# Will this change to a Trainium2 kernel pass its check?

The kernel runs 3 model parts in a row (ditl, mixerb, mamba370) on the 8 cores of one Trainium2 chip. It is written with Tile and Bass and kept as a source tree under src/, which a build step joins into one file. The check builds it, runs it in the instruction-level simulator with the race detector on, and compares the outputs with a reference. The source before the change passes.

## The change

~~~diff
--- a/src/common/memory_map.py
+++ b/src/common/memory_map.py
@@ -76,8 +76,10 @@
     _x = _put(f"x{_i}", [128, 1024], BF16, "boot", "norm1", at=110_208 if _i == 0 else None)
 _put("xh", [128, 4, 1024], BF16, "norm1", "norm1")
 _put("hT", [128, 8, 512], BF16, "norm1", "qkv")
-WORK = _put("qz", [128, 2, 512], BF16, "boot", "attn") - 2048
-_put("kz", [128, 2, 512], BF16, "boot", "attn")
+WORK = _put("qz_b", [128, 2, 256], BF16, "boot", "attn") - 1024
+_put("qz_a", [128, 2, 256], BF16, "boot", "attn")
+for _n in "01":
+    _put("kz_" + _n, [128, 512], BF16, "boot", "attn")
 _put("val", [128, 4, 2, 66], BF16, "boot", "attn")
 for _i in range(2):
     _put(f"probT_{_i}", [128, 4, 256], BF16, "attn", "attn")
--- a/src/ditl/attention.py
+++ b/src/ditl/attention.py
@@ -10,24 +10,26 @@
     sb, pe, act, dve = prog.sb, prog.pe, prog.act, prog.dve
     with prog.section("attention") as sec:
         a = Attention(prog, sec)
-        a.scores(0, 1)
-        v = [qkv.values(prog, sec, j) for j in (0, 1)]
-        a.scores(2, 3)
-        v.append(qkv.values(prog, sec, 2))
+        a.scores(0, 1, 2)
+        v = [qkv.values(prog, sec, 0)]
+        a.scores(3)
         a.rows(0)
-        v.append(qkv.values(prog, sec, 3))
+        v.append(qkv.values(prog, sec, 1))
         a.exponentials(0)
         a.rows(1)
-        rest = mod.rest(prog, sec)
-        a.ready = qkv.copy_values(prog, v[-1])
+        v.append(qkv.values(prog, sec, 2))
+        first = qkv.copy_values(prog, 0, v[1])
         a.exponentials(1)
-        a.scores(4, 5)
-        a.lent = own.turn(prog, sec, a.filled[1])
+        v.append(qkv.values(prog, sec, 3))
+        a.ready = qkv.copy_values(prog, 1, v[3])
+        rest = mod.rest(prog, sec, first)
         a.values(0, rest)
         a.values(1)
         a.scale("b")
+        a.scores(4, 5)
+        a.turn("b")
+        a.lent = own.turn(prog, sec, a.filled[1])
         a.scores(6, 7)
-        a.turn("b")
         for group in (2, 3):
             a.rows(group)
             a.exponentials(group)
@@ -35,22 +37,22 @@
             a.values(group)
         a.scale("a")
         a.turn("a")
-        sec.hold(pe, sb("qz"), sb("kz"), sb("val"), sb("ident"), sb("neg_max"), *prog.both("probT"), *prog.both("mix"))
-        sec.hold(act, sb("qz"), *prog.both("probT"), *prog.banks.pairs)
-        sec.hold(dve, sb("stat2"), sb("neg_max"), *prog.both("mix"), *prog.banks.pairs)
+        sec.hold(pe, sb("qz_b"), sb("qz_a"), *prog.both("kz"), sb("val"), sb("ident"), sb("neg_max"), *prog.both("probT"), *prog.both("mix"))
+        sec.hold(act, sb("qz_b"), sb("qz_a"), *prog.both("probT"), *prog.banks.pairs)
+        sec.hold(dve, sb("stat2"), sb("neg_max"), sb("val"), *prog.both("mix"), *prog.banks.pairs)
 class Attention:
     def __init__(self, prog, sec):
         self.prog, self.sec = prog, sec
         self.max, self.filled, self.exped, self.valued, self.scaled, self.sent = {}, {}, {}, {}, {}, {}
         self.tiles = 0
-    def cols(self, group):
-        return slice(HALF, 2 * HALF) if group < 2 else slice(0, HALF)
+    def queries(self, group):
+        return self.prog.sb("qz_b" if group < 2 else "qz_a")[:, group % 2, :]
     def scores(self, *units):
         prog, nc, sb, pe, dve = self.prog, self.prog.nc, self.prog.sb, self.prog.pe, self.prog.dve
         for u in units:
             (qt, head), out = UNITS[u], prog.banks.f32(S_BANKS[u % 3])
             pe.after(self.max.get(u - 3), self.filled.get((u - 3) // 2), self.lent if u == 6 else None)
-            m = pe.up(nc.tensor.matmul(out, sb("qz")[:, head, qt * 128 : (qt + 1) * 128], sb("kz")[:, head, :], start=True, stop=True))
+            m = pe.up(nc.tensor.matmul(out, self.queries(u // 2)[:, qt % 2 * 128 : (qt % 2 + 1) * 128], sb(f"kz_{head}")[:], start=True, stop=True))
             dve.after(m)
             self.max[u] = dve.up(nc.vector.tensor_reduce(sb("neg_max")[:, u : u + 1], out, X, ALU.max, negate=True))
     def rows(self, group):
@@ -61,7 +63,7 @@
             u = 2 * group + i
             inst = nc.tensor.matmul(bank[at : at + 1, i * 128 : (i + 1) * 128], sb("neg_max")[:, u : u + 1], sb("ident")[:], start=True, stop=True)
         act.after(pe.up(inst))
-        self.filled[group] = act.up(nc.scalar.copy(sb("qz")[at : at + 1, group % 2, self.cols(group)], bank[at : at + 1, 0:HALF]))
+        self.filled[group] = act.up(nc.scalar.copy(self.queries(group)[at : at + 1, :], bank[at : at + 1, 0:HALF]))
     def exponentials(self, group):
         prog, nc, sb, pe, act, head = self.prog, self.prog.nc, self.prog.sb, self.prog.pe, self.prog.act, group % 2
         prob = sb(f"probT_{head}")
@@ -73,7 +75,7 @@
             pe.after(self.exped.get(n - 3))
             for i in range(2):
                 kt = 2 * pair + i
-                inst = nc.tensor.matmul(out[:, i * HALF : (i + 1) * HALF], sb("kz")[:, head, kt * 128 : (kt + 1) * 128], sb("qz")[:, head, self.cols(group)],
+                inst = nc.tensor.matmul(out[:, i * HALF : (i + 1) * HALF], sb(f"kz_{head}")[:, kt * 128 : (kt + 1) * 128], self.queries(group),
                                         start=True, stop=True)
             act.after(pe.up(inst), self.valued.get(group - 2))
             self.exped[n] = act.up(nc.scalar.activation(prob[:, 2 * pair : 2 * pair + 2, :].rearrange("p k q -> p (k q)"), out, ACTF.Exp))
--- a/src/ditl/mod.py
+++ b/src/ditl/mod.py
@@ -2,7 +2,7 @@
 from src.common import idle
 ALU, X = mybir.AluOpType, mybir.AxisListType.X
 BANK, COND_BANK = 6, 4
-REST_BANK = 7
+REST_BANK = 6
 FIRST = {"a": 0, "b": 16}
 def project(prog, sec):
     nc, sb, pe, act = prog.nc, prog.sb, prog.pe, prog.act
@@ -23,8 +23,9 @@
     m = act.up(nc.scalar.copy(mine[:], ps[:, 0 : mine.shape[1]]))
     sec.free(m, mine, prog.banks.pair(BANK // 2))
     idle.table(prog, "exp")
-def rest(prog, sec):
+def rest(prog, sec, free):
     nc, sb = prog.nc, prog.sb
+    prog.pe.after(free)
     w, cond, mine, ps = sb("w_mod_b"), sb("cond"), sb("mod_mine_b"), prog.banks.f32(REST_BANK)
     for g in range(mine.shape[1]):
         inst = nc.tensor.matmul(ps[:, g : g + 1], w[:, g * 128 : (g + 1) * 128], cond[:], start=True, stop=True)
--- a/src/ditl/qkv.py
+++ b/src/ditl/qkv.py
@@ -3,7 +3,7 @@
 from src.ditl.mod import add_up, view
 from src.ditl.config import B_K, B_Q, FT, HALF, QK_SCALE, SCALE1, SHIFT1
 ALU, ACTF = mybir.AluOpType, mybir.ActivationFunctionType
-Q_BANK, K_BANK, V_BANK = 4, 7, 6
+Q_BANK, K_BANK, V_BANKS = 4, 3, (6, 7)
 WARM_BANK = 5
 ON_ACT = (2, 3, 7)
 HEADS = (slice(0, 64), slice(64, 128))
@@ -41,40 +41,46 @@
         place(prog, sec, q, k, mq)
 def place(prog, sec, q, k, ready):
     nc, sb, act, dve = prog.nc, prog.sb, prog.act, prog.dve
-    qz, kz, col, eighth = sb("qz"), sb("kz"), sb("col_a"), sb("b_q8")
+    kz, col, eighth = prog.both("kz"), sb("col_a"), sb("b_q8")
     act.after(act.up(nc.scalar.activation(eighth[:], col[:, B_Q : B_Q + 1], ACTF.Copy, scale=QK_SCALE)), ready)
     dve.after(ready)
-    for head, rows in enumerate(HEADS):
-        m_k = act.up(nc.scalar.activation(kz[rows, head, :], k[rows, :], ACTF.Identity, bias=col[rows, B_K : B_K + 1]))
-        m_q = dve.up(nc.vector.tensor_scalar(qz[rows, head, HALF:], q[rows, HALF:], col[rows, B_Q : B_Q + 1], QK_SCALE, ALU.add, ALU.mult))
+    def query(half, head):
+        rows, cols = HEADS[head], slice(HALF, 2 * HALF) if half == "b" else slice(0, HALF)
+        return act.up(nc.scalar.activation(sb("qz_" + half)[rows, head, :], q[rows, cols], ACTF.Identity, bias=eighth[rows, :], scale=QK_SCALE))
+    low, high = HEADS
+    sec.free(act.up(nc.scalar.activation(kz[0][low, :], k[low, :], ACTF.Identity, bias=col[low, B_K : B_K + 1])), kz[0])
+    m_q = dve.up(nc.vector.tensor_scalar(sb("qz_b")[low, 0, :], q[low, HALF:], col[low, B_Q : B_Q + 1], QK_SCALE, ALU.add, ALU.mult))
+    sec.free(m_q, sb("qz_b"))
+    m_k = dve.up(nc.vector.tensor_scalar(kz[1][high, :], k[high, :], col[high, B_K : B_K + 1], None, ALU.add))
+    sec.free(m_k, kz[1])
+    sec.free(query("b", 1), sb("qz_b"))
     act.after(m_q)
-    for head, rows in enumerate(HEADS):
-        m = act.up(nc.scalar.activation(qz[rows, head, 0:HALF], q[rows, 0:HALF], ACTF.Identity, bias=eighth[rows, :], scale=QK_SCALE))
-    sec.free(m_k, kz, prog.banks.pair(K_BANK // 2))
-    sec.free(m_q, qz)
-    sec.free(m, qz, prog.banks.pair(Q_BANK // 2), eighth)
-    for lane, mark in ((act, m), (dve, m_q)):
-        sec.free(mark, sb("mod"), col)
+    query("a", 0)
+    m = query("a", 1)
+    sec.free(m, sb("qz_a"))
+    sec.hold(dve, prog.banks.pair(K_BANK // 2), col, sb("mod"))
+    sec.hold(act, prog.banks.pair(Q_BANK // 2), prog.banks.pair(K_BANK // 2), eighth, sb("mod"), col)
 def values(prog, sec, j):
     nc, sb, pe = prog.nc, prog.sb, prog.pe
-    hT, out = sb("hT"), prog.banks.f32(V_BANK)[:, j * 128 : (j + 1) * 128]
+    hT, out = sb("hT"), prog.banks.f32(V_BANKS[j // 2])[:, j % 2 * 128 : (j % 2 + 1) * 128]
     nc.tensor.matmul(out, sb("ones_row")[0:1, 0:128], sb("b_v")[:], start=True, stop=False)
     for ft in range(FT):
         inst = nc.tensor.matmul(out, hT[:, ft, j * 128 : (j + 1) * 128], sb("w_v")[:, ft, :], start=False, stop=ft == FT - 1)
     m = pe.up(inst)
-    sec.free(m, hT, sb("w_v"), sb("b_v"), sb("ones_row"), prog.banks.pair(V_BANK // 2))
+    sec.free(m, hT, sb("w_v"), sb("b_v"), sb("ones_row"))
     return m
-def copy_values(prog, ready):
-    dst, src = prog.sb("val")[:, :, :, 0:64], prog.banks.f32(V_BANK).rearrange("p (j h e) -> p j h e", j=4, h=2)
+def copy_values(prog, i, ready):
+    dst, src = prog.sb("val")[:, 2 * i : 2 * i + 2, :, 0:64], prog.banks.f32(V_BANKS[i])[:, 0:256].rearrange("p (j h e) -> p j h e", j=2, h=2)
     prog.dve.after(ready)
     return prog.dve.up(prog.nc.vector.tensor_copy(dst, src))
 def frame(prog):
-    nc, pool, qz, kz, val = prog.nc, prog.pool, prog.sb("qz"), prog.sb("kz"), prog.sb("val")
+    nc, sb, pool, kz, val = prog.nc, prog.sb, prog.pool, prog.both("kz"), prog.sb("val")
     with prog.section("frame") as sec:
         for head, rows in enumerate(reversed(HEADS)):
-            nc.gpsimd.memset(qz[rows, head, :], 0.0)
-            pool.after(pool.up(nc.gpsimd.memset(kz[rows, head, :], 0.0)))
-            nc.gpsimd.memset(kz[rows.start : rows.start + 1, head, :], 1.0)
+            for half in "ba":
+                nc.gpsimd.memset(sb("qz_" + half)[rows, head, :], 0.0)
+            pool.after(pool.up(nc.gpsimd.memset(kz[head][rows, :], 0.0)))
+            nc.gpsimd.memset(kz[head][rows.start : rows.start + 1, :], 1.0)
         m = pool.up(nc.gpsimd.memset(val[:, :, :, 64:65], 1.0))
-        sec.free(m, qz, kz, val)
+        sec.free(m, sb("qz_b"), sb("qz_a"), *kz, val)
 
~~~

## Review

The change splits qz and kz into four tiles, moves the score order, the V banks and the REST bank. The question here: what do the sections, after, up, hold and banks of src/ditl/attention.py look like before the change?

~~~text
$ cat -n src/ditl/attention.py | sed -n '1,80p'
1	from concourse import mybir
2	from src.ditl import mod, own, qkv
3	from src.ditl.config import HALF, ROW_AT
4	ALU, ACTF = mybir.AluOpType, mybir.ActivationFunctionType
5	X = mybir.AxisListType.X
6	UNITS = [(qt, head) for half in (1, 0) for head in (0, 1) for qt in (2 * half, 2 * half + 1)]
7	S_BANKS, ST_BANKS, O_BANKS = (0, 1, 2), (3, 4, 5), (6, 7)
8	TURN_AT = 256
9	def attend(prog):
10	    sb, pe, act, dve = prog.sb, prog.pe, prog.act, prog.dve
11	    with prog.section("attention") as sec:
12	        a = Attention(prog, sec)
13	        a.scores(0, 1)
14	        v = [qkv.values(prog, sec, j) for j in (0, 1)]
15	        a.scores(2, 3)
16	        v.append(qkv.values(prog, sec, 2))
17	        a.rows(0)
18	        v.append(qkv.values(prog, sec, 3))
19	        a.exponentials(0)
20	        a.rows(1)
21	        rest = mod.rest(prog, sec)
22	        a.ready = qkv.copy_values(prog, v[-1])
23	        a.exponentials(1)
24	        a.scores(4, 5)
25	        a.lent = own.turn(prog, sec, a.filled[1])
26	        a.values(0, rest)
27	        a.values(1)
28	        a.scale("b")
29	        a.scores(6, 7)
30	        a.turn("b")
31	        for group in (2, 3):
32	            a.rows(group)
33	            a.exponentials(group)
34	        for group in (2, 3):
35	            a.values(group)
36	        a.scale("a")
37	        a.turn("a")
38	        sec.hold(pe, sb("qz"), sb("kz"), sb("val"), sb("ident"), sb("neg_max"), *prog.both("probT"), *prog.both("mix"))
39	        sec.hold(act, sb("qz"), *prog.both("probT"), *prog.banks.pairs)
40	        sec.hold(dve, sb("stat2"), sb("neg_max"), *prog.both("mix"), *prog.banks.pairs)
41	class Attention:
42	    def __init__(self, prog, sec):
43	        self.prog, self.sec = prog, sec
44	        self.max, self.filled, self.exped, self.valued, self.scaled, self.sent = {}, {}, {}, {}, {}, {}
45	        self.tiles = 0
46	    def cols(self, group):
47	        return slice(HALF, 2 * HALF) if group < 2 else slice(0, HALF)
48	    def scores(self, *units):
49	        prog, nc, sb, pe, dve = self.prog, self.prog.nc, self.prog.sb, self.prog.pe, self.prog.dve
50	        for u in units:
51	            (qt, head), out = UNITS[u], prog.banks.f32(S_BANKS[u % 3])
52	            pe.after(self.max.get(u - 3), self.filled.get((u - 3) // 2), self.lent if u == 6 else None)
53	            m = pe.up(nc.tensor.matmul(out, sb("qz")[:, head, qt * 128 : (qt + 1) * 128], sb("kz")[:, head, :], start=True, stop=True))
54	            dve.after(m)
55	            self.max[u] = dve.up(nc.vector.tensor_reduce(sb("neg_max")[:, u : u + 1], out, X, ALU.max, negate=True))
56	    def rows(self, group):
57	        prog, nc, sb, pe, act = self.prog, self.prog.nc, self.prog.sb, self.prog.pe, self.prog.act
58	        at, bank = ROW_AT[group % 2], prog.banks.f32(S_BANKS[(2 * group + 1) % 3])
59	        pe.after(self.max[2 * group + 1])
60	        for i in range(2):
61	            u = 2 * group + i
62	            inst = nc.tensor.matmul(bank[at : at + 1, i * 128 : (i + 1) * 128], sb("neg_max")[:, u : u + 1], sb("ident")[:], start=True, stop=True)
63	        act.after(pe.up(inst))
64	        self.filled[group] = act.up(nc.scalar.copy(sb("qz")[at : at + 1, group % 2, self.cols(group)], bank[at : at + 1, 0:HALF]))
65	    def exponentials(self, group):
66	        prog, nc, sb, pe, act, head = self.prog, self.prog.nc, self.prog.sb, self.prog.pe, self.prog.act, group % 2
67	        prob = sb(f"probT_{head}")
68	        pe.after(self.filled[group])
69	        for pair in range(2):
70	            n = self.tiles
71	            self.tiles += 1
72	            out = prog.banks.f32(ST_BANKS[n % 3])
73	            pe.after(self.exped.get(n - 3))
74	            for i in range(2):
75	                kt = 2 * pair + i
76	                inst = nc.tensor.matmul(out[:, i * HALF : (i + 1) * HALF], sb("kz")[:, head, kt * 128 : (kt + 1) * 128], sb("qz")[:, head, self.cols(group)],
77	                                        start=True, stop=True)
78	            act.after(pe.up(inst), self.valued.get(group - 2))
79	            self.exped[n] = act.up(nc.scalar.activation(prob[:, 2 * pair : 2 * pair + 2, :].rearrange("p k q -> p (k q)"), out, ACTF.Exp))
80	    def values(self, group, *free):
~~~

The question here: what do values, scale and turn wait for, and which banks do they write?

~~~text
$ cat -n src/ditl/attention.py | sed -n '80,140p'
80	    def values(self, group, *free):
81	        prog, nc, sb, pe, head = self.prog, self.prog.nc, self.prog.sb, self.prog.pe, group % 2
82	        prob = sb(f"probT_{head}")
83	        pe.after(self.exped[2 * group + 1], self.ready, *free)
84	        for i in range(2):
85	            pe.after(self.sent.get(i) if group == 2 else None)
86	            out = prog.banks.f32(O_BANKS[i])[:, head * 66 : head * 66 + 65]
87	            for kt in range(4):
88	                inst = nc.tensor.matmul(out, prob[:, kt, i * 128 : (i + 1) * 128], sb("val")[:, kt, head, 0:65], start=kt == 0, stop=kt == 3)
89	        self.valued[group] = pe.up(inst)
90	    def scale(self, half):
91	        prog, nc, sb, dve = self.prog, self.prog.nc, self.prog.sb, self.prog.dve
92	        dve.after(self.valued[1 if half == "b" else 3])
93	        for i in range(2):
94	            out = prog.banks.f32(O_BANKS[i])[:, 0:132].rearrange("p (h e) -> p h e", h=2)
95	            inv = sb("stat2")[:, 2 * i : 2 * i + 2]
96	            dve.after(dve.up(nc.vector.reciprocal(inv, out[:, :, 64])))
97	            self.scaled[i] = dve.up(nc.vector.tensor_tensor(sb(f"mix_{i}")[:].rearrange("p (h e) -> p h e", h=2), out[:, :, 0:64],
98	                                                            inv.unsqueeze(2).to_broadcast([128, 2, 64]), ALU.mult))
99	    def turn(self, half):
100	        prog, nc, sb, pe, dve = self.prog, self.prog.nc, self.prog.sb, self.prog.pe, self.prog.dve
101	        dest = sb("mixT_" + half)
102	        for i in range(2):
103	            out = prog.banks.b16(O_BANKS[i])[:, 2 * TURN_AT : 2 * TURN_AT + 128]
104	            pe.after(self.scaled[i])
105	            dve.after(pe.up(nc.tensor.transpose(out, sb(f"mix_{i}")[:], sb("ident")[:])))
106	            self.sent[i] = dve.up(nc.vector.tensor_copy(dest[:, 4 * i : 4 * i + 4, :].rearrange("p r t -> p (r t)"), out))
107	        self.sec.free(self.sent[1], dest)
~~~

attention calls qkv.values and copy_values. The question here: how does src/ditl/qkv.py use its banks, and what does each section free or hold before the change?

~~~text
$ cat -n src/ditl/qkv.py | sed -n '1,80p'
1	from concourse import mybir
2	from src.common import idle
3	from src.ditl.mod import add_up, view
4	from src.ditl.config import B_K, B_Q, FT, HALF, QK_SCALE, SCALE1, SHIFT1
5	ALU, ACTF = mybir.AluOpType, mybir.ActivationFunctionType
6	Q_BANK, K_BANK, V_BANK = 4, 7, 6
7	WARM_BANK = 5
8	ON_ACT = (2, 3, 7)
9	HEADS = (slice(0, 64), slice(64, 128))
10	def project(prog):
11	    nc, sb, banks = prog.nc, prog.sb, prog.banks
12	    pe, act, dve = prog.pe, prog.act, prog.dve
13	    hT, mod, col = sb("hT"), view(prog), sb("col_a")
14	    with prog.section("qkv") as sec:
15	        ready = add_up(prog, sec, "a")
16	        act.after(ready)
17	        dve.after(ready)
18	        made = []
19	        for ft in range(FT):
20	            src = banks.b16(ft // 2)[:, ft % 2 * 512 : (ft % 2 + 1) * 512]
21	            scale, shift = mod[:, SCALE1, ft : ft + 1], mod[:, SHIFT1, ft : ft + 1]
22	            if ft in ON_ACT:
23	                act.after(made[6] if ft == 7 else None)
24	                made.append(act.up(nc.scalar.activation(hT[:, ft, :], src, ACTF.Identity, bias=shift, scale=scale)))
25	            else:
26	                made.append(dve.up(nc.vector.tensor_scalar(hT[:, ft, :], src, scale, shift, ALU.mult, ALU.add)))
27	        sec.free(made[3], banks.pair(0))
28	        sec.free(made[1], banks.pair(0))
29	        sec.free(made[7], banks.pair(1))
30	        sec.free(made[5], banks.pair(1))
31	        idle.keep_warm(prog, sec, WARM_BANK, 2)
32	        q, k = banks.f32(Q_BANK), banks.f32(K_BANK)
33	        for ft in range(FT):
34	            pe.after(made[ft])
35	            nc.tensor.matmul(k, sb("w_k")[:, ft, :], hT[:, ft, :], start=ft == 0, stop=ft == FT - 1)
36	            inst = nc.tensor.matmul(q, sb("w_q")[:, ft, :], hT[:, ft, :], start=ft == 0, stop=ft == FT - 1)
37	        mq = pe.up(inst)
38	        sec.free(mq, sb("w_q"), sb("w_k"))
39	        for made_last in (made[6], made[7]):
40	            sec.free(made_last, hT)
41	        place(prog, sec, q, k, mq)
42	def place(prog, sec, q, k, ready):
43	    nc, sb, act, dve = prog.nc, prog.sb, prog.act, prog.dve
44	    qz, kz, col, eighth = sb("qz"), sb("kz"), sb("col_a"), sb("b_q8")
45	    act.after(act.up(nc.scalar.activation(eighth[:], col[:, B_Q : B_Q + 1], ACTF.Copy, scale=QK_SCALE)), ready)
46	    dve.after(ready)
47	    for head, rows in enumerate(HEADS):
48	        m_k = act.up(nc.scalar.activation(kz[rows, head, :], k[rows, :], ACTF.Identity, bias=col[rows, B_K : B_K + 1]))
49	        m_q = dve.up(nc.vector.tensor_scalar(qz[rows, head, HALF:], q[rows, HALF:], col[rows, B_Q : B_Q + 1], QK_SCALE, ALU.add, ALU.mult))
50	    act.after(m_q)
51	    for head, rows in enumerate(HEADS):
52	        m = act.up(nc.scalar.activation(qz[rows, head, 0:HALF], q[rows, 0:HALF], ACTF.Identity, bias=eighth[rows, :], scale=QK_SCALE))
53	    sec.free(m_k, kz, prog.banks.pair(K_BANK // 2))
54	    sec.free(m_q, qz)
55	    sec.free(m, qz, prog.banks.pair(Q_BANK // 2), eighth)
56	    for lane, mark in ((act, m), (dve, m_q)):
57	        sec.free(mark, sb("mod"), col)
58	def values(prog, sec, j):
59	    nc, sb, pe = prog.nc, prog.sb, prog.pe
60	    hT, out = sb("hT"), prog.banks.f32(V_BANK)[:, j * 128 : (j + 1) * 128]
61	    nc.tensor.matmul(out, sb("ones_row")[0:1, 0:128], sb("b_v")[:], start=True, stop=False)
62	    for ft in range(FT):
63	        inst = nc.tensor.matmul(out, hT[:, ft, j * 128 : (j + 1) * 128], sb("w_v")[:, ft, :], start=False, stop=ft == FT - 1)
64	    m = pe.up(inst)
65	    sec.free(m, hT, sb("w_v"), sb("b_v"), sb("ones_row"), prog.banks.pair(V_BANK // 2))
66	    return m
67	def copy_values(prog, ready):
68	    dst, src = prog.sb("val")[:, :, :, 0:64], prog.banks.f32(V_BANK).rearrange("p (j h e) -> p j h e", j=4, h=2)
69	    prog.dve.after(ready)
70	    return prog.dve.up(prog.nc.vector.tensor_copy(dst, src))
71	def frame(prog):
72	    nc, pool, qz, kz, val = prog.nc, prog.pool, prog.sb("qz"), prog.sb("kz"), prog.sb("val")
73	    with prog.section("frame") as sec:
74	        for head, rows in enumerate(reversed(HEADS)):
75	            nc.gpsimd.memset(qz[rows, head, :], 0.0)
76	            pool.after(pool.up(nc.gpsimd.memset(kz[rows, head, :], 0.0)))
77	            nc.gpsimd.memset(kz[rows.start : rows.start + 1, head, :], 1.0)
78	        m = pool.up(nc.gpsimd.memset(val[:, :, :, 64:65], 1.0))
79	        sec.free(m, qz, kz, val)
~~~

The question here: in which lines of src are section, after, up, hold and free defined?

~~~text
$ grep -rnE 'def (after|up|hold|free|section|sb|f32|both|pair|pairs|flush|take)\b|^class ' src
src/ditl/attention.py:41:class Attention:
src/ditl/ffn.py:8:def both(prog, half):
src/ditl/ffn.py:11:def up(prog, half):
src/mixerb/channel_mix.py:11:    def up(m):
src/common/arena.py:16:class Arena:
src/common/banks.py:4:class Banks:
src/common/banks.py:7:    def pair(self, i):
src/common/banks.py:9:    def f32(self, bank):
src/common/stream.py:2:class Queue:
src/common/stream.py:8:class Stream:
src/common/lanes.py:2:class Lane:
src/common/lanes.py:6:    def up(self, inst):
src/common/lanes.py:10:    def after(self, *marks):
src/common/lanes.py:14:class Section:
src/common/lanes.py:23:    def free(self, mark, *tensors):
src/common/lanes.py:25:    def hold(self, lane, *tensors):
src/common/exchange.py:12:class Exchange:
src/common/program.py:9:class Program:
src/common/program.py:20:    def section(self, name):
src/common/program.py:25:    def both(self, name):
src/common/program.py:27:    def sb(self, name):
src/build.py:43:class Module:
~~~

qkv.py line 20 reads banks ft // 2, so bank 3 for ft 6 and 7, and the change makes K_BANK 3. Hazards: k matmul over unread bank 3; values and rest over bank 6; the new score order. The question here: what do Lane and Section do?

~~~text
$ cat -n src/common/lanes.py | sed -n '1,60p'
1	ENGINES = ("pe", "act", "dve", "pool")
2	class Lane:
3	    def __init__(self, tc, name, engine):
4	        self.name, self.eng, self.n = name, engine, 0
5	        self.sem = tc.alloc_semaphore("lane_" + name)
6	    def up(self, inst):
7	        inst.then_inc(self.sem, 1)
8	        self.n += 1
9	        return (self, self.n)
10	    def after(self, *marks):
11	        for m in marks:
12	            if m is not None:
13	                self.eng.wait_ge(m[0].sem, m[1])
14	class Section:
15	    def __init__(self, prog, name):
16	        self.prog, self.name, self.done, self.held = prog, name, {}, []
17	    def __enter__(self):
18	        for lane in self.prog.lanes:
19	            lane.n = 0
20	        self.guard = self.prog.tc.tile_critical(name=self.name, done=self.done)
21	        self.guard.__enter__()
22	        return self
23	    def free(self, mark, *tensors):
24	        self.done.setdefault((mark[0].sem, mark[1]), []).extend(t[:] for t in tensors)
25	    def hold(self, lane, *tensors):
26	        self.held.append((lane, tensors))
27	    def loaded(self, sem, count, *tensors):
28	        self.done.setdefault((sem, count), []).extend(t[:] for t in tensors)
29	    def __exit__(self, kind, value, trace):
30	        if kind is None:
31	            for lane, tensors in [h for h in self.held if h[0].n]:
32	                self.free((lane, lane.n), *tensors)
33	            for lane in self.prog.lanes:
34	                if lane.n:
35	                    self.done.setdefault((lane.sem, lane.n), [])
36	        return self.guard.__exit__(kind, value, trace)
37	def make_lanes(tc):
38	    nc = tc.nc
39	    return [Lane(tc, n, e) for n, e in zip(ENGINES, (nc.tensor, nc.scalar, nc.vector, nc.gpsimd))]
~~~

The grep placed pair and f32 in src/common/banks.py. The question here: does bank 3 of f32 and of b16 name the same bytes?

~~~text
$ cat -n src/common/banks.py | sed -n '1,40p'
1	from concourse import mybir
2	F32, BF16 = mybir.dt.float32, mybir.dt.bfloat16
3	WORDS = 512
4	class Banks:
5	    def __init__(self, nc):
6	        self.pairs = [nc.alloc_psum_tensor(f"pair{i}", [128, 2 * WORDS], F32) for i in range(4)]
7	    def pair(self, i):
8	        return self.pairs[i]
9	    def f32(self, bank):
10	        return self.pairs[bank // 2][:, bank % 2 * WORDS : (bank % 2 + 1) * WORDS]
11	    def b16(self, bank):
12	        return self.f32(bank).bitcast(BF16)
13	    def wide(self, i, cols):
14	        return self.pairs[i][:].rearrange("p (b c) -> p b c", b=2)[:, :, :cols]
~~~

The change edits src/ditl/mod.py. The question here: which banks do project and rest use before it?

~~~text
$ cat -n src/ditl/mod.py | sed -n '1,70p'
1	from concourse import mybir
2	from src.common import idle
3	ALU, X = mybir.AluOpType, mybir.AxisListType.X
4	BANK, COND_BANK = 6, 4
5	REST_BANK = 7
6	FIRST = {"a": 0, "b": 16}
7	def project(prog, sec):
8	    nc, sb, pe, act = prog.nc, prog.sb, prog.pe, prog.act
9	    w, cond, mine, ps = sb("w_mod_a"), sb("cond"), sb("mod_mine_a"), prog.banks.f32(BANK)
10	    idle.table(prog, "silu")
11	    row, col = sb("cond_in"), prog.banks.f32(COND_BANK)[:, 0:1]
12	    m = pe.up(nc.tensor.matmul(col, row[:], sb("ones_row")[0:1, 0:1], start=True, stop=True))
13	    sec.free(m, row, sb("ones_row"))
14	    act.after(m)
15	    m = act.up(nc.scalar.activation(cond[:], col, mybir.ActivationFunctionType.Silu))
16	    sec.free(m, prog.banks.pair(COND_BANK // 2))
17	    pe.after(m)
18	    for g in range(mine.shape[1]):
19	        inst = nc.tensor.matmul(ps[:, g : g + 1], w[:, g * 128 : (g + 1) * 128], cond[:], start=True, stop=True)
20	    m = pe.up(inst)
21	    sec.free(m, w, cond)
22	    act.after(m)
23	    m = act.up(nc.scalar.copy(mine[:], ps[:, 0 : mine.shape[1]]))
24	    sec.free(m, mine, prog.banks.pair(BANK // 2))
25	    idle.table(prog, "exp")
26	def rest(prog, sec):
27	    nc, sb = prog.nc, prog.sb
28	    w, cond, mine, ps = sb("w_mod_b"), sb("cond"), sb("mod_mine_b"), prog.banks.f32(REST_BANK)
29	    for g in range(mine.shape[1]):
30	        inst = nc.tensor.matmul(ps[:, g : g + 1], w[:, g * 128 : (g + 1) * 128], cond[:], start=True, stop=True)
31	    m = prog.pe.up(inst)
32	    sec.free(m, w, cond)
33	    prog.act.after(m)
34	    m = prog.act.up(nc.scalar.copy(mine[:], ps[:, 0 : mine.shape[1]]))
35	    sec.free(m, mine)
36	    return m
37	def add_up(prog, sec, part):
38	    nc, sb, dve = prog.nc, prog.sb, prog.dve
39	    every, first = sb("mod_all_" + part), FIRST[part]
40	    out = sb("mod")[:, first : first + every.shape[2]]
41	    dve.after(dve.up(nc.vector.tensor_reduce(out, every[:].rearrange("p r g -> p g r"), X, ALU.add)))
42	    m = dve.up(nc.vector.tensor_tensor(out, out, sb("col_m")[:, first : first + every.shape[2]], ALU.add))
43	    sec.free(m, every, sb("col_m"), sb("mod"))
44	    return m
45	def first(prog):
46	    with prog.section("mod_a") as sec:
47	        project(prog, sec)
48	def add_rest(prog):
49	    with prog.section("mod_sum") as sec:
50	        add_up(prog, sec, "b")
51	def add_ones(prog):
52	    nc, col, pool = prog.nc, prog.sb("col_m"), prog.pool
53	    with prog.section("mod_ones") as sec:
54	        for c in (1, 4):
55	            m = pool.up(nc.gpsimd.tensor_scalar(col[:, 8 * c : 8 * c + 8], col[:, 8 * c : 8 * c + 8], 1.0, None, ALU.add))
56	        sec.free(m, col)
57	def view(prog):
58	    return prog.sb("mod")[:].rearrange("p (c t) -> p c t", c=6)
~~~

Attention calls own.turn, and qkv calls idle.keep_warm. The question here: which lines define turn and ROW_AT, and which lines touch a bank by number?

~~~text
$ grep -rnE 'def (turn|keep_warm|table)|ROW_AT|banks\.(b16|f32|pair)|_BANKS? ?=|_BANK, ' src
src/ditl/norm1.py:7:WARM_BANK, COLUMN_BANK = 4, 7
src/ditl/norm1.py:25:        idle.keep_warm(prog, sec, WARM_BANK, 6)
src/ditl/norm1.py:31:                inst = nc.tensor.transpose(prog.banks.b16(ft // 2)[:, c : c + 128], xh[:, j, ft * 128 : (ft + 1) * 128], sb("ident")[:])
src/ditl/norm1.py:33:                idle.keep_warm(prog, sec, WARM_BANK, 3)
src/ditl/norm1.py:38:        sec.free(pe.up(inst), xh, sb("ident"), prog.banks.pair(0), prog.banks.pair(1))
src/ditl/proj.py:10:SUM_BANK, SQUARE_BANK, WARM_BANK = 2, 3, 6
src/ditl/proj.py:16:        idle.keep_warm(prog, sec, WARM_BANK, 1)
src/ditl/proj.py:17:        centered = center(prog, sec, sb("h2_b"), sb("x1h_b"), SUM_BANK, rounded)
src/ditl/proj.py:20:        rooted = deviation(prog, sec, sb("root_b"), range(FT), EPS, SQUARE_BANK, squared)
src/ditl/proj.py:25:        centered = center(prog, sec, sb("h2_a"), sb("x1h_a"), SUM_BANK, rounded)
src/ditl/proj.py:28:        idle.keep_warm(prog, sec, WARM_BANK, 2)
src/ditl/proj.py:29:        deviation(prog, sec, sb("root_a"), range(FT), EPS, SQUARE_BANK, squared, rooted)
src/ditl/proj.py:30:        idle.keep_warm(prog, sec, WARM_BANK, 6)
src/ditl/proj.py:37:        out = prog.banks.f32(BANKS[half][i // 4])[:, i % 4 * OWN : (i % 4 + 1) * OWN]
src/ditl/proj.py:41:        out = prog.banks.f32(BANKS[half][b])
src/ditl/proj.py:56:        att = prog.banks.f32(BANKS[half][b])[:, 0:128].rearrange("p (f t) -> p f t", f=4)
src/ditl/proj.py:60:    sec.free(rounded, prog.banks.pair(BANKS[half][0] // 2))
src/ditl/config.py:6:ROW_AT = (64, 0)
src/ditl/mod.py:4:BANK, COND_BANK = 6, 4
src/ditl/mod.py:5:REST_BANK = 7
src/ditl/mod.py:9:    w, cond, mine, ps = sb("w_mod_a"), sb("cond"), sb("mod_mine_a"), prog.banks.f32(BANK)
src/ditl/mod.py:11:    row, col = sb("cond_in"), prog.banks.f32(COND_BANK)[:, 0:1]
src/ditl/mod.py:16:    sec.free(m, prog.banks.pair(COND_BANK // 2))
src/ditl/mod.py:24:    sec.free(m, mine, prog.banks.pair(BANK // 2))
src/ditl/mod.py:28:    w, cond, mine, ps = sb("w_mod_b"), sb("cond"), sb("mod_mine_b"), prog.banks.f32(REST_BANK)
src/ditl/fold.py:20:    w, out, shift = sb("w_up"), prog.banks.f32(BANK)[:, 0:4], sb("shift2")
src/ditl/fold.py:28:    sec.free(m, sb("b_up"), sb("col_a"), prog.banks.pair(BANK // 2))
src/ditl/own.py:6:def turn(prog, sec, free):
src/ditl/own.py:8:    xo, xoT, bank = sb("xo"), sb("xoT"), prog.banks.b16(BANK)
src/ditl/finish.py:8:BANK, ROW_BANKS = 5, (3, 4)
src/ditl/finish.py:12:    out = prog.banks.f32(BANK)[:, 0 : FT * OWN]
src/ditl/finish.py:18:        sec.free(m, prog.banks.pair(BANK // 2))
src/ditl/attention.py:3:from src.ditl.config import HALF, ROW_AT
src/ditl/attention.py:7:S_BANKS, ST_BANKS, O_BANKS = (0, 1, 2), (3, 4, 5), (6, 7)
src/ditl/attention.py:39:        sec.hold(act, sb("qz"), *prog.both("probT"), *prog.banks.pairs)
src/ditl/attention.py:40:        sec.hold(dve, sb("stat2"), sb("neg_max"), *prog.both("mix"), *prog.banks.pairs)
src/ditl/attention.py:51:            (qt, head), out = UNITS[u], prog.banks.f32(S_BANKS[u % 3])
src/ditl/attention.py:58:        at, bank = ROW_AT[group % 2], prog.banks.f32(S_BANKS[(2 * group + 1) % 3])
src/ditl/attention.py:72:            out = prog.banks.f32(ST_BANKS[n % 3])
src/ditl/attention.py:86:            out = prog.banks.f32(O_BANKS[i])[:, head * 66 : head * 66 + 65]
(144 lines in all)
~~~

f32 and b16 of bank 3 are the same bytes; norm1.py line 31 fills bank ft // 2. The question here: what does src/common/idle.py show about keep_warm, whose call stands before the k matmul?

~~~text
$ grep -rnE '.*' src/common/idle.py
1:SETS = {"silu": "silu_and_others", "exp": "natural_log_exp_and_others", "gelu": "gelu_apprx_tanh_and_others"}
2:def table(prog, name):
3:    prog.nc.scalar.preload_act_table_set(SETS[name])
4:def keep_warm(prog, sec, bank, n):
5:    for _ in range(n):
6:        inst = prog.nc.tensor.matmul(prog.banks.f32(bank), prog.sb("zeros")[:, 0:128], prog.sb("zeros")[:], start=True, stop=True)
7:    sec.free(prog.pe.up(inst), prog.sb("zeros"), prog.banks.pair(bank // 2))
~~~

keep_warm waits for nothing in the section. norm1.py line 38 frees pairs 0 and 1 on a pe mark. The question here: what do its lines show of who writes bank 3 before the qkv section?

~~~text
$ cat -n src/ditl/norm1.py | sed -n '1,60p'
1	from concourse import mybir
2	from src.common import consts, idle
3	from src.common.norms import inverse_root, root_and_shift, stats_from
4	from src.ditl.config import EPS, FT, MEAN, RSTD, SHIFT, VAR
5	ALU, ACTF = mybir.AluOpType, mybir.ActivationFunctionType
6	ON_ACT = (0, 1)
7	WARM_BANK, COLUMN_BANK = 4, 7
8	BANKS = range(4)
9	def normalize(prog):
10	    nc, sb, pe, act, dve = prog.nc, prog.sb, prog.pe, prog.act, prog.dve
11	    xh, st = sb("xh"), sb("stat1")
12	    x, s = [sb(f"x{j}") for j in range(4)], [st[:, j, :] for j in range(4)]
13	    with prog.section("norm1") as sec:
14	        normed = {}
15	        for j in range(4):
16	            m = stats_from(prog, [x[j][:, 0:512], x[j][:, 512:1024]], s[j])
17	            if j in ON_ACT:
18	                act.after(root_and_shift(prog, s[j], EPS))
19	                normed[j] = act.up(nc.scalar.activation(xh[:, j, :], x[j][:], ACTF.Identity, bias=s[j][:, SHIFT : SHIFT + 1], scale=s[j][:, RSTD : RSTD + 1]))
20	            else:
21	                normed[j] = inverse_root(prog, s[j][:, RSTD : RSTD + 1], s[j][:, VAR : VAR + 1], EPS, m)
22	        for j in (2, 3):
23	            dve.after(normed[j])
24	            normed[j] = dve.up(nc.vector.tensor_scalar(xh[:, j, :], x[j][:], s[j][:, MEAN : MEAN + 1], s[j][:, RSTD : RSTD + 1], ALU.subtract, ALU.mult))
25	        idle.keep_warm(prog, sec, WARM_BANK, 6)
26	        for j in range(4):
27	            sec.free(normed[j], x[j])
28	            pe.after(normed[j])
29	            for ft in range(FT):
30	                c = (ft % 2) * 512 + j * 128
31	                inst = nc.tensor.transpose(prog.banks.b16(ft // 2)[:, c : c + 128], xh[:, j, ft * 128 : (ft + 1) * 128], sb("ident")[:])
32	            if j == 0:
33	                idle.keep_warm(prog, sec, WARM_BANK, 3)
34	            if j == 1:
35	                consts.turn_columns(prog, sec, "a", COLUMN_BANK)
36	        sec.hold(dve, st, *x)
37	        sec.hold(act, st, sb("eps"))
38	        sec.free(pe.up(inst), xh, sb("ident"), prog.banks.pair(0), prog.banks.pair(1))
~~~

norm1.py line 31 leaves ft 6 and 7 in bank 3. The grep placed turn in src/ditl/own.py. The question here: which bank does it write, and what does it wait for?

~~~text
$ cat -n src/ditl/own.py | sed -n '1,30p'
1	from concourse import mybir
2	from src.ditl.mod import view
3	from src.ditl.config import B_DN, FT, GATE2, SHIFT2
4	ALU = mybir.AluOpType
5	BANK = 0
6	def turn(prog, sec, free):
7	    nc, sb, pe, act = prog.nc, prog.sb, prog.pe, prog.act
8	    xo, xoT, bank = sb("xo"), sb("xoT"), prog.banks.b16(BANK)
9	    pe.after(free)
10	    for ft in range(FT):
11	        inst = nc.tensor.transpose(bank[:, ft * 64 : (ft + 1) * 64], xo[:, ft * 128 : (ft + 1) * 128], sb("ident")[0:64, 0:64])
12	    m = pe.up(inst)
13	    sec.free(m, xo)
14	    act.after(m)
15	    copied = act.up(nc.scalar.copy(xoT[:].rearrange("p f t -> p (f t)"), bank[:, 0:512]))
16	    sec.free(copied, xoT)
17	    return copied
18	def biases(prog):
19	    nc, sb, pool = prog.nc, prog.sb, prog.pool
20	    mod, col, gated = view(prog), sb("col_a"), sb("gated")
21	    with prog.section("own_biases") as sec:
22	        nc.gpsimd.tensor_copy(sb("shift2")[:], mod[:, SHIFT2, :])
23	        m = pool.up(nc.gpsimd.tensor_tensor(gated[:], mod[:, GATE2, :], col[:, B_DN : B_DN + 8], ALU.mult))
24	        sec.free(m, sb("mod"), col, gated, sb("shift2"))
~~~

own.turn uses bank 0 with its free mark. The k matmul at ft 0 is left unordered with the bank 3 reads. The question here: does the check report the bank 3 race?

## Verdict

1. The change sets K_BANK to 3 (before: 7); the loop of project in src/ditl/qkv.py is not changed.
2. norm1.py line 31 leaves the transposes of ft 6 and 7 in bank 3 (ft // 2). qkv.py lines 20 to 26 read them in the same section as the k matmul: ft 6 on DVE, ft 7 on ACT after made[6].
3. Line 35 writes k at ft 0 with start=True. Line 34 makes PE wait for made[0] only at that point. banks.py lines 9 to 12 give f32(3) and b16(3) the same bytes. Bank 7 kept them apart before; nothing orders them now, as only after() orders engines inside the section. This hazard likely fires, and weighs most.
4. rest in bank 6 waits for first, the copy of v[1]; values(0) waits for rest and a.ready. This hazard is closed.
5. Scores: u 3 waits max[0]; u 4 waits max[1] and filled[0]; u 5 waits max[2] and filled[1]; u 6 waits max[3], filled[1] and lent, after own.turn in bank 0. Each mark is made before its wait, so no cycle was found within the section. This hazard is closed.
6. Exact detector wording was not read; the unordered overwrite likely shows as a data race before outputs are compared.

Forecast: data race.

## The check

~~~text
tile_stack_ditl_mixerb_mamba370.py: 49 modules, 1914 lines
E   concourse.bass_interp.WorkerRaceCondition: Worker process crashed during simulation: 1 (exit code 1), 2 (exit code 1), 3 (exit code 1), 4 (exit code 1), 5 (exit code 1), 6 (exit code 1), 7 (exit code 1), 8 (exit code 1)
E   Worker 1 raised bass_rust.PsumBankConflict: PSUM bank conflict (core 0): DVE READ(pair1) and the earlier PE WRITE(pair1) both use PSUM bank 3, partitions 0-31, and nothing orders them: the earlier instruction is PE instruction #65 and engine DVE is only synchronized with PE instructions through #60. Two engines may not access one 2048-byte PSUM bank within the same 32-partition quadrant at the same time, reads included and whether or not their bytes overlap (here partitions 0-127 on PE and 0-127 on DVE): the bank is one single-ported RAM per partition and the hardware does not arbitrate. On trn2 the NEFF runs to completion and NRT reports TRAINIUM_NC_ERROR_TYPE_PSUM_COLLISION (NRT_EXEC_COMPLETED_WITH_ERR, code 1004), a colliding read can return corrupted data and a colliding Activation or DVE write is mostly dropped; measured for every pairing of a PE write, an Activation read or write and a DVE read or write in one block, clean across quadrants and across banks. Order the two with a semaphore wait, or put them on different banks. (neuron-cc's scheduler fences such pairs, in a pa
E   Prior Instruction I-545 :  PE Matmult wait:S[lane_dve]>=20 out=[dt.float32@pair1_set+512:[[1024, 128], [1, 512]]] in=[dt.bfloat16@timed_kernel/hT_159_set+512:[[4096, 128], [1, 512]], dt.bfloat16@timed_kernel/w_k_134_set+128:[[1024, 128], [1, 128]]] start_tensor_calc=False stop_tensor_calc=False tile_size=(128, 128) tile_position=(0, 0)  layer=timed_kernel
E   Current Instruction I-536 : DVE TensorScalarPtr out=[dt.bfloat16@timed_kernel/hT_159_set+3072:[[4096, 128], [1, 512]]] in=[dt.bfloat16@pair1_set+1024:[[2048, 128], [1, 512]], dt.float32@timed_kernel/mod_119_set+14:[[48, 128], [1, 1]], dt.float32@timed_kernel/mod_119_set+6:[[48, 128], [1, 1]]] op0=AluOpType.mult reverse0=False op1=AluOpType.add reverse1=False apply_transpose=False is_tensor_scalar_addr=False is_scalar_tensor_tensor=False is_tensor_tensor_scan=False negate_second_output=False  update:S[lane_dve]++1 layer=timed_kernel
E   Prior WRITE AP: PhysicalAccessPattern(ap=[[1024, 128], [1, 512]], offset=512, dtype=dt.float32, dynamic_ap_info=None, memref='pair1', memsetref='pair1_set', shape_register=None, bass_ap=None)
E   Current READ AP: PhysicalAccessPattern(ap=[[2048, 128], [1, 512]], offset=1024, dtype=dt.bfloat16, dynamic_ap_info=None, memref='pair1', memsetref='pair1_set', shape_register=None, bass_ap=None)
E   Prior Instruction Traceback:
E     File "test_sim_stack_ditl_mixerb_mamba370.py", line 1161, in test_tile_stack_ditl_mixerb_mamba370
E       _rtest()
E     File "test_sim_stack_ditl_mixerb_mamba370.py", line 867, in test_tile_stack_ditl_mixerb_mamba370
E       _ret = tile_stack_ditl_mixerb_mamba370_kernel(tc, ins, outs)
E     File "src/main.py:8, in tile_stack_ditl_mixerb_mamba370_kernel
E       schedule__run(tc, ins, outs)
E     File "src/schedule.py:26, in schedule__run
E       ditl_plan__begin(prog)
E     File "src/ditl/plan.py:10, in ditl_plan__begin
E       ditl_qkv__project(prog)
E     File "src/ditl/qkv.py:35, in ditl_qkv__project
E       nc.tensor.matmul(k, sb("w_k")[:, ft, :], hT[:, ft, :], start=ft == 0, stop=ft == ditl_config__FT - 1)
E   Current Instruction Traceback:
E     File "test_sim_stack_ditl_mixerb_mamba370.py", line 1161, in test_tile_stack_ditl_mixerb_mamba370
E       _rtest()
E     File "test_sim_stack_ditl_mixerb_mamba370.py", line 867, in test_tile_stack_ditl_mixerb_mamba370
E       _ret = tile_stack_ditl_mixerb_mamba370_kernel(tc, ins, outs)
E     File "src/main.py:8, in tile_stack_ditl_mixerb_mamba370_kernel
E       schedule__run(tc, ins, outs)
E     File "src/schedule.py:26, in schedule__run
E       ditl_plan__begin(prog)
E     File "src/ditl/plan.py:10, in ditl_plan__begin
E       ditl_qkv__project(prog)
E     File "src/ditl/qkv.py:26, in ditl_qkv__project
E       made.append(dve.up(nc.vector.tensor_scalar(hT[:, ft, :], src, scale, shift, ditl_qkv__ALU.mult, ditl_qkv__ALU.add)))
E   (The other workers' errors are in this exception's `raised`, and on stderr.)
1 failed
~~~

## Finding the cause

The check reported the bank 3 conflict, DVE line 26 against PE line 35. The question here: to whom does 02-tile.md leave order in the section?

~~~text
$ cat -n docs/trainium-docs/programming-models/02-tile.md | sed -n '116,170p'
(library or docs, not printed)
~~~

The check put the fault in project of src/ditl/qkv.py. The question here: what do the bank line and place read after the change, as the file stands now?

~~~text
$ cat -n src/ditl/qkv.py | sed -n '1,66p'
1	from concourse import mybir
2	from src.common import idle
3	from src.ditl.mod import add_up, view
4	from src.ditl.config import B_K, B_Q, FT, HALF, QK_SCALE, SCALE1, SHIFT1
5	ALU, ACTF = mybir.AluOpType, mybir.ActivationFunctionType
6	Q_BANK, K_BANK, V_BANKS = 4, 3, (6, 7)
7	WARM_BANK = 5
8	ON_ACT = (2, 3, 7)
9	HEADS = (slice(0, 64), slice(64, 128))
10	def project(prog):
11	    nc, sb, banks = prog.nc, prog.sb, prog.banks
12	    pe, act, dve = prog.pe, prog.act, prog.dve
13	    hT, mod, col = sb("hT"), view(prog), sb("col_a")
14	    with prog.section("qkv") as sec:
15	        ready = add_up(prog, sec, "a")
16	        act.after(ready)
17	        dve.after(ready)
18	        made = []
19	        for ft in range(FT):
20	            src = banks.b16(ft // 2)[:, ft % 2 * 512 : (ft % 2 + 1) * 512]
21	            scale, shift = mod[:, SCALE1, ft : ft + 1], mod[:, SHIFT1, ft : ft + 1]
22	            if ft in ON_ACT:
23	                act.after(made[6] if ft == 7 else None)
24	                made.append(act.up(nc.scalar.activation(hT[:, ft, :], src, ACTF.Identity, bias=shift, scale=scale)))
25	            else:
26	                made.append(dve.up(nc.vector.tensor_scalar(hT[:, ft, :], src, scale, shift, ALU.mult, ALU.add)))
27	        sec.free(made[3], banks.pair(0))
28	        sec.free(made[1], banks.pair(0))
29	        sec.free(made[7], banks.pair(1))
30	        sec.free(made[5], banks.pair(1))
31	        idle.keep_warm(prog, sec, WARM_BANK, 2)
32	        q, k = banks.f32(Q_BANK), banks.f32(K_BANK)
33	        for ft in range(FT):
34	            pe.after(made[ft])
35	            nc.tensor.matmul(k, sb("w_k")[:, ft, :], hT[:, ft, :], start=ft == 0, stop=ft == FT - 1)
36	            inst = nc.tensor.matmul(q, sb("w_q")[:, ft, :], hT[:, ft, :], start=ft == 0, stop=ft == FT - 1)
37	        mq = pe.up(inst)
38	        sec.free(mq, sb("w_q"), sb("w_k"))
39	        for made_last in (made[6], made[7]):
40	            sec.free(made_last, hT)
41	        place(prog, sec, q, k, mq)
42	def place(prog, sec, q, k, ready):
43	    nc, sb, act, dve = prog.nc, prog.sb, prog.act, prog.dve
44	    kz, col, eighth = prog.both("kz"), sb("col_a"), sb("b_q8")
45	    act.after(act.up(nc.scalar.activation(eighth[:], col[:, B_Q : B_Q + 1], ACTF.Copy, scale=QK_SCALE)), ready)
46	    dve.after(ready)
47	    def query(half, head):
48	        rows, cols = HEADS[head], slice(HALF, 2 * HALF) if half == "b" else slice(0, HALF)
49	        return act.up(nc.scalar.activation(sb("qz_" + half)[rows, head, :], q[rows, cols], ACTF.Identity, bias=eighth[rows, :], scale=QK_SCALE))
50	    low, high = HEADS
51	    sec.free(act.up(nc.scalar.activation(kz[0][low, :], k[low, :], ACTF.Identity, bias=col[low, B_K : B_K + 1])), kz[0])
52	    m_q = dve.up(nc.vector.tensor_scalar(sb("qz_b")[low, 0, :], q[low, HALF:], col[low, B_Q : B_Q + 1], QK_SCALE, ALU.add, ALU.mult))
53	    sec.free(m_q, sb("qz_b"))
54	    m_k = dve.up(nc.vector.tensor_scalar(kz[1][high, :], k[high, :], col[high, B_K : B_K + 1], None, ALU.add))
55	    sec.free(m_k, kz[1])
56	    sec.free(query("b", 1), sb("qz_b"))
57	    act.after(m_q)
58	    query("a", 0)
59	    m = query("a", 1)
60	    sec.free(m, sb("qz_a"))
61	    sec.hold(dve, prog.banks.pair(K_BANK // 2), col, sb("mod"))
62	    sec.hold(act, prog.banks.pair(Q_BANK // 2), prog.banks.pair(K_BANK // 2), eighth, sb("mod"), col)
63	def values(prog, sec, j):
64	    nc, sb, pe = prog.nc, prog.sb, prog.pe
65	    hT, out = sb("hT"), prog.banks.f32(V_BANKS[j // 2])[:, j % 2 * 128 : (j % 2 + 1) * 128]
66	    nc.tensor.matmul(out, sb("ones_row")[0:1, 0:128], sb("b_v")[:], start=True, stop=False)
~~~

The traceback names line 10 of src/ditl/plan.py for qkv.project. The question here: which sections stand between qkv and attention in that file?

~~~text
$ cat -n src/ditl/plan.py | sed -n '1,30p'
1	from src.common import consts
2	from src.ditl import attention, ffn, finish, mod, norm1, own, proj, qkv
3	def modulate(prog):
4	    mod.first(prog)
5	    prog.exchange.gather("mod_a", prog.sb("mod_mine_a"))
6	    consts.columns(prog, "m", 7)
7	    mod.add_ones(prog)
8	def begin(prog):
9	    norm1.normalize(prog)
10	    qkv.project(prog)
11	def attend(prog):
12	    attention.attend(prog)
13	    prog.exchange.gather("mod_b", prog.sb("mod_mine_b"))
14	    for half in "ba":
15	        prog.exchange.scatter("mix_" + half, prog.sb("mixT_" + half))
16	    mod.add_rest(prog)
17	    own.biases(prog)
18	def project(prog):
19	    proj.project(prog)
20	    for half in "ba":
21	        prog.exchange.gather("h2_" + half, prog.sb("h2_" + half))
22	        prog.exchange.gather("root_" + half, prog.sb("root_" + half))
23	def feed_forward(prog):
24	    sb, exchange = prog.sb, prog.exchange
25	    ffn.both(prog, "b")
26	    exchange.scatter_parts("part_b")
27	    ffn.up(prog, "a")
28	    consts.columns(prog, "b", 7)
29	    finish.finish(prog, "b")
30	    exchange.gather("y0_b", sb("y0_b")[:, 0:6, :])
~~~

plan.py puts qkv.project right after norm1.normalize, and attention follows it. place reads q on bank 4 and k on K_BANK by partition halves; 02-tile.md line 118 leaves order in the section to the kernel. The question for this run: does the check pass with k in bank 5?

The message names DVE instruction I-536 (src/ditl/qkv.py line 26, reading ft 6 from pair1 at bf16 offset 1024, which is bank 3) and PE instruction I-545 (line 35, writing k to pair1 at f32 offset 512, bank 3 too). norm1.py line 31 puts the transposes of ft 6 and 7 in bank 3. PE waits for made[ft] before each k matmul (line 34), and the first, at ft 0, for made[0]. So it overwrites bank 3 before DVE makes hT for ft 6 and ACT for ft 7. The change set it off on line 6, where K_BANK went from 7 to 3. Bank 5, in the pair of Q_BANK, holds only the results of keep_warm at this point, which PE itself writes ahead of the k matmuls.

~~~diff
--- a/src/ditl/qkv.py
+++ b/src/ditl/qkv.py
@@ -3,7 +3,7 @@
 from src.ditl.mod import add_up, view
 from src.ditl.config import B_K, B_Q, FT, HALF, QK_SCALE, SCALE1, SHIFT1
 ALU, ACTF = mybir.AluOpType, mybir.ActivationFunctionType
-Q_BANK, K_BANK, V_BANKS = 4, 3, (6, 7)
+Q_BANK, K_BANK, V_BANKS = 4, 5, (6, 7)
 WARM_BANK = 5
 ON_ACT = (2, 3, 7)
 HEADS = (slice(0, 64), slice(64, 128))
@@ -59,7 +59,7 @@
     m = query("a", 1)
     sec.free(m, sb("qz_a"))
     sec.hold(dve, prog.banks.pair(K_BANK // 2), col, sb("mod"))
-    sec.hold(act, prog.banks.pair(Q_BANK // 2), prog.banks.pair(K_BANK // 2), eighth, sb("mod"), col)
+    sec.hold(act, prog.banks.pair(Q_BANK // 2), eighth, sb("mod"), col)
 def values(prog, sec, j):
     nc, sb, pe = prog.nc, prog.sb, prog.pe
     hT, out = sb("hT"), prog.banks.f32(V_BANKS[j // 2])[:, j % 2 * 128 : (j % 2 + 1) * 128]
~~~

The bank 3 conflict should go away. In bank 5 ACT reads partitions 0 to 63 of k and DVE 64 to 127, so no quadrant is shared. Attention still leaves V in banks 6 and 7. The check likely passes.

~~~text
tile_stack_ditl_mixerb_mamba370.py: 49 modules, 1914 lines
Relative error of output 0 in the simulator: 2.399e-03
Relative error of output 1 in the simulator: 4.913e-03
Relative error of output 2 in the simulator: 6.450e-03
1 passed
~~~

The fix was run again with one part left out at a time (lines of the changed kernel):
- src/ditl/qkv.py:6: needed; without it: E   concourse.bass_interp.WorkerRaceCondition: Worker process crashed during simulation: 1 (exit code 1), 2 (exit code 1), 5 (exit code 1), 6 (exit code 1), 7 (exit code 1), 8 (exit code 1)
- src/ditl/qkv.py:62: not needed, the check passes without it.

What is left of the fix, which passes:

~~~diff
--- a/src/ditl/qkv.py
+++ b/src/ditl/qkv.py
@@ -3,7 +3,7 @@
 from src.ditl.mod import add_up, view
 from src.ditl.config import B_K, B_Q, FT, HALF, QK_SCALE, SCALE1, SHIFT1
 ALU, ACTF = mybir.AluOpType, mybir.ActivationFunctionType
-Q_BANK, K_BANK, V_BANKS = 4, 3, (6, 7)
+Q_BANK, K_BANK, V_BANKS = 4, 5, (6, 7)
 WARM_BANK = 5
 ON_ACT = (2, 3, 7)
 HEADS = (slice(0, 64), slice(64, 128))
~~~

## Why

The change set K_BANK in src/ditl/qkv.py from 7 to 3. Bank 3, in pair1, holds the transposes of ft 6 and 7 from norm1.py line 31, which DVE and ACT read at lines 26 and 24. PE starts writing k there at line 35 after line 34 has waited for made[0], so nothing orders its first writes with those reads. In the run, worker 1 raised PsumBankConflict between the DVE read of ft 6 (line 26) and the k matmul that reads hT at offset 512, ft 1 (line 35). With K_BANK at 5 alone the check passed; without that edit WorkerRaceCondition came back.

With k matmuls that wait for made[ft] one ft at a time, k failed in bank 3, one of the banks that the hT instructions read, and held in banks 7 and 5, outside them.

Read before the verdict: src/ditl/attention.py:1-80, src/ditl/attention.py:80-140, src/ditl/qkv.py:1-80, src/common/lanes.py:1-60, src/common/banks.py:1-40, src/ditl/mod.py:1-70, src/ditl/norm1.py:1-60, src/ditl/own.py:1-30.
